# Will this change to a Trainium2 kernel pass its check?

The kernel runs 3 model parts in a row (vith, stable3, phimoe) on the 8 cores of one Trainium2 chip. It is written with Tile and Bass and kept as a source tree under src/, which a build step joins into one file. The check builds it, runs it in the instruction-level simulator with the race detector on, and compares the outputs with a reference. The source before the change passes.

## The change

~~~diff
--- a/src/common/rank0.py
+++ b/src/common/rank0.py
@@ -9,11 +9,11 @@
 class Rank0:
     def __init__(self, env):
         self.env, self.waiting = env, []
-    def publish(self, out, mine, first, tiles):
+    def publish(self, out, mine, first, tiles, col=0):
         env, (rows, width) = self.env, mine.shape
         env.arena.count += 1
         whole = env.nc.dram_tensor(f"rows_{env.arena.count}", [CORES * rows, width], BF16)
-        to = out[128 * first:128 * (first + tiles), :].rearrange("(i r b) d -> r i b d", r=CORES, b=16)
+        to = out[128 * first:128 * (first + tiles), col:col + width].rearrange("(i r b) d -> r i b d", r=CORES, b=16)
         with env.tc.collective(replica_groups=GROUPS, shared_outs=[whole[:, :]], sems=1, stream=f"rank0.{env.arena.count}") as cc:
             for arm in env.tc.SwitchCoreId([POOL], n=ARMS):
                 rank = arm.logical % CORES
--- a/src/phimoe/config.py
+++ b/src/phimoe/config.py
@@ -1,5 +1,9 @@
 TOKENS, DIM, KT = 256, 2048, 16
-EXPERTS, FF, FT, FW = 2, 448, 4, 112
+EXPERTS, FF = 2, 448
+CHUNK, CHUNKS = 64, TOKENS // 64
 EPS = 1e-6
 OWN = 32
+FT = 7
+HALVES = 2
+HALF = DIM // HALVES
 
--- a/src/phimoe/down.py
+++ /dev/null
@@ -1,17 +0,0 @@
-from src.common import mm
-from src.common.exchange import Exchange
-from src.phimoe import config as c
-def open_exchange(env):
-    env.got_moe = env.place("phimoe.got")
-    env.moves["y2"] = Exchange(env, env.got_moe)
-def run(env):
-    part = env.place("phimoe.part")
-    for i in range(2):
-        for n in range(4):
-            cols = slice(n * 512, (n + 1) * 512)
-            ps = env.bank(4 + n, [128, 512], name="down3")
-            mm.group(env, ps[:], [(env.hidT3[:, e * c.FT + f, i * 128:(i + 1) * 128], env.w_down3[e][:, f, cols])
-                                  for e in range(c.EXPERTS) for f in range(c.FT)])
-            mm.copy(env, "act" if n % 2 else "dve", part[:, i, cols], ps[:])
-    env.moves["y2"].scatter(part, "R (S b) i d -> S (R b) i d", b=16)
-
--- /dev/null
+++ b/src/phimoe/expert.py
@@ -0,0 +1,38 @@
+from concourse import mybir
+from src.common import mm, norm, turn
+from src.phimoe import config as c
+ACT = mybir.ActivationFunctionType
+def gather(env, sel, banks):
+    hT = env.place("phimoe.hT")
+    for first in range(0, c.KT, 4):
+        ps = env.bank(banks[first // 4 % len(banks)], [128, 4, 2 * c.CHUNK], name="hT3")
+        for n in range(4):
+            mm.group(env, ps[:, n, :], [(turn.features(env.h_all[:, i, :], c.KT, first + n), sel[:, i, :]) for i in range(2)])
+        for n in range(4):
+            k = first + n
+            norm.gain_bias(env, "act" if n % 2 else "dve", hT[:, k, :], ps[:, n, :], env.consts.column("phimoe_g_m", k), env.consts.column("phimoe_b_m", k))
+    return hT
+def hidden(env, e, hT, bank, copy=0):
+    nc, w = env.nc, env.w_in[e][:].rearrange("p k (j m) -> p k m j", m=c.FT)
+    ps = env.bank(bank, [128, c.FT, c.CHUNK], name="up3")
+    for m in range(c.FT):
+        mm.group(env, ps[:, m, :], [(w[:, k, m, :], hT[:, k, e * c.CHUNK:(e + 1) * c.CHUNK]) for k in range(c.KT)])
+    silu, hid = env.place("phimoe.silu", e), env.place("phimoe.hid", e + c.EXPERTS * copy)
+    for odd in range(2):
+        rows, n = slice(64 * odd, 64 * odd + 64), 4 - odd
+        nc.scalar.activation(silu[rows, 0:n, :], ps[0:64, odd::2, :], ACT.Silu)
+        nc.vector.tensor_mul(hid[rows, 0:n, :], silu[rows, 0:n, :], ps[64:128, odd::2, :])
+    return hid
+def down(env, hids, n, y, bank, engine):
+    cols = slice(n * 512, (n + 1) * 512)
+    ps = env.bank(bank, [2 * c.CHUNK, 512], name="down3")
+    for q in range(4):
+        rows = slice(0, 128 if q < 3 else 64)
+        for e, hid in enumerate(hids):
+            env.nc.tensor.matmul(ps[e * c.CHUNK:(e + 1) * c.CHUNK, :], hid[rows, q, :], env.w_down3[e][rows, q, cols], start=q == 0, stop=q == 3)
+    mm.copy(env, engine, y[:, cols], ps[:])
+def scatter(env, back, y, n, i, bank):
+    ps = env.bank(bank, [128, 512], name="back3")
+    env.nc.tensor.matmul(ps[:], back[:, i, :], y[:, n * 512:(n + 1) * 512], start=True, stop=True)
+    return ps
+
--- a/src/phimoe/hand.py
+++ b/src/phimoe/hand.py
@@ -1,25 +1,14 @@
-from src.common import mm, norm, turn
-from src.common.env import BF16, F32
+from src.common import norm
+from src.common.env import BF16
 from src.common.exchange import Exchange
 from src.phimoe import config as c
 def open_exchange(env):
-    env.hT3_all = env.place("phimoe.hT_all")
-    env.moves["hT3"] = Exchange(env, env.hT3_all)
+    env.h_all = env.place("phimoe.h_all")
+    env.moves["h"] = Exchange(env, env.h_all)
 def run(env):
-    nc, x2 = env.nc, env.y1[0][:, 0:c.DIM]
+    x2 = env.y1[0][:, 0:c.DIM]
     mean, rstd = norm.stats_of(env, [norm.pieces(x2, c.DIM, 512)], c.EPS)
-    hn, hT = env.place("phimoe.hn"), env.place("phimoe.hT")
+    hn = env.place("phimoe.hn")
     norm.normalize(env, hn[:], x2, mean, rstd)
-    pt = env.bank(0, [128, c.KT, c.OWN], BF16, "hT3")
-    for k in range(c.KT):
-        turn.block(env, pt[:, k, :], turn.features(hn, c.KT, k))
-    for k in range(c.KT):
-        norm.gain_bias(env, "act" if k % 2 else "dve", hT[:, k, :], pt[:, k, :], env.consts.column("phimoe_g_m", k), env.consts.column("phimoe_b_m", k))
-    env.moves["hT3"].gather(hT, "R p k j -> S p R k j")
-    env.gate_rows = env.place("phimoe.gate_rows")
-    for e in range(c.EXPERTS):
-        ps = env.bank(1 + e, [128, c.TOKENS], F32, "gate_row")
-        for i in range(2):
-            nc.tensor.matmul(ps[:, i * 128:(i + 1) * 128], env.gates[:, i, e:e + 1].to_broadcast([128, 128]), env.consts.ident[:], start=True, stop=True)
-        mm.copy(env, "act", env.gate_rows[:, e, :], ps[:])
+    env.moves["h"].gather(hn, "R (i b) d -> S (R b) i d", b=16)
 
--- /dev/null
+++ b/src/phimoe/layer.py
@@ -0,0 +1,37 @@
+from src.common import mm
+from src.common.exchange import Exchange
+from src.phimoe import config as c
+from src.phimoe import expert, route, spill
+def prepare(env):
+    route.slots(env, 7)
+    env.sel, env.back = route.select(env, 0, 6, 0)
+def open_exchanges(env):
+    env.got_moe = [env.place("phimoe.got", half) for half in range(c.HALVES)]
+    for half in range(c.HALVES):
+        env.moves["y2", half] = Exchange(env, env.got_moe[half])
+def run(env, filler):
+    over = env.nc.values_load(env.flag[0:1, 0:1], min_val=0, max_val=1)
+    hT = expert.gather(env, env.sel, (0, 1, 2, 3))
+    hids = [expert.hidden(env, e, hT, 4 + e) for e in range(c.EXPERTS)]
+    spill.run(env, over)
+    filler()
+    y = env.place("phimoe.y")
+    for half in range(c.HALVES):
+        part = env.place("phimoe.part", half)
+        for n in (2 * half, 2 * half + 1):
+            expert.down(env, hids, n, y, n % 2, "act")
+            for i in range(2):
+                ps = expert.scatter(env, env.back, y, n, i, 2 + (2 * n + i) % 4)
+                mm.copy(env, "act" if i else "dve", part[:, i, (n % 2) * 512:(n % 2) * 512 + 512], ps[:])
+        spill.add(env, over, part, half)
+        env.moves["y2", half].scatter(part, "R (S b) i d -> S (R b) i d", b=16)
+def reduce(env, half):
+    y2 = env.place("phimoe.y2", half)
+    for n in range(2):
+        ps, at = env.bank(2 * half + n, [c.OWN, 512], name="y2"), half * c.HALF + n * 512
+        env.nc.tensor.matmul(ps[:], env.consts.ident[0:c.OWN, 0:c.OWN], env.y1[0][:, at:at + 512], start=True, stop=False)
+        for i in range(2):
+            env.nc.tensor.matmul(ps[:], env.consts.window(i, c.OWN), env.got_moe[half][:, i, n * 512:(n + 1) * 512], start=False, stop=i == 1)
+        mm.copy(env, "act" if n else "dve", y2[:, n * 512:(n + 1) * 512], ps[:])
+    return y2
+
--- a/src/phimoe/load.py
+++ b/src/phimoe/load.py
@@ -2,19 +2,14 @@
 from src.phimoe import config as c
 from src.vith.load import rows_of
 PACKET = 2048
-def _experts(env, name):
-    ws = [env.place("phimoe." + name, e) for e in range(c.EXPERTS)]
-    return ws, [Load(w, (w[:], rows_of(env.ins["phimoe_" + name][e, :, :])), packet=PACKET) for e, w in enumerate(ws)]
-def gate(env):
-    env.w_gate, loads = _experts(env, "w_gate")
-    return loads
-def up(env):
-    env.w_up3, loads = _experts(env, "w_up")
-    return loads
+def up(env, e):
+    w = env.w_in[e] = env.place(f"phimoe.w_in.{e}")
+    return [Load(w, *((w[:, :, n * c.FF:(n + 1) * c.FF], rows_of(env.ins["phimoe_" + name][e, :, :])) for n, name in enumerate(("w_gate", "w_up"))))]
 def down(env):
     env.w_down3 = [env.place("phimoe.w_down", e) for e in range(c.EXPERTS)]
-    rows = [env.ins["phimoe_w_down"][e, :, :].rearrange("(k p) d -> k p d", p=c.FW) for e in range(c.EXPERTS)]
-    return [Load(w, *((w[:, f, :], rows[e][f, :, :]) for f in range(c.FT)), packet=PACKET) for e, w in enumerate(env.w_down3)]
+    rows = [env.ins["phimoe_w_down"][e, :, :].rearrange("(j m) d -> m j d", m=c.FT) for e in range(c.EXPERTS)]
+    return [Load(w, *((w[64 * (m % 2):64 * (m % 2) + 64, m // 2, :], rows[e][m, :, :]) for m in range(c.FT)), packet=PACKET)
+            for e, w in enumerate(env.w_down3)]
 def gates(env):
     g = env.gates = env.place("phimoe.gates")
     return [Load(g, (g[:], env.ins["phimoe_gates"][:, :].rearrange("(i p) e -> p i e", p=128)))]
--- a/src/phimoe/plan.py
+++ b/src/phimoe/plan.py
@@ -1,20 +1,30 @@
+from concourse import mybir
 from src.common.arena import Buf
 from src.common.env import BF16, F32, P
 from src.phimoe import config as c
+SLOTS = c.EXPERTS * c.CHUNK
 BUFFERS = (
-    Buf("phimoe.w_gate", (P, c.KT, c.FF), BF16, "vith.up.z", "phimoe.up", c.EXPERTS),
-    Buf("phimoe.w_up", (P, c.KT, c.FF), BF16, "stable3.qkv", "phimoe.up", c.EXPERTS),
-    Buf("phimoe.w_down", (c.FW, c.FT, c.DIM), BF16, "stable3.attn", "phimoe.down", c.EXPERTS),
-    Buf("phimoe.gates", (P, 2, c.EXPERTS), BF16, "start", "phimoe.up"),
-    Buf("phimoe.gate_rows", (P, c.EXPERTS, c.TOKENS), BF16, "phimoe.hand", "phimoe.up"),
+    Buf("phimoe.w_in.0", (P, c.KT, 2 * c.FF), BF16, "vith.up.z", "phimoe.up"),
+    Buf("phimoe.w_in.1", (P, c.KT, 2 * c.FF), BF16, "stable3.qkv", "phimoe.up"),
+    Buf("phimoe.w_down", (P, 4, c.DIM), BF16, "stable3.attn", "phimoe.down", c.EXPERTS),
+    Buf("phimoe.gates", (P, 2, c.EXPERTS), BF16, "start", "phimoe.down"),
+    Buf("phimoe.route", (P, 6, 2, c.EXPERTS), F32, "vith.up.z", "phimoe.down"),
+    Buf("phimoe.upper", (P, P), BF16, "start", "vith.down.z"),
+    Buf("phimoe.all_ones", (P, P), BF16, "start", "vith.down.z"),
+    Buf("phimoe.iota", (P, c.CHUNK), F32, "start", "phimoe.down"),
+    Buf("phimoe.sel", (P, 2, SLOTS), BF16, "vith.up.z", "phimoe.down", 2),
+    Buf("phimoe.spread", (P, 2, SLOTS), BF16, "vith.up.z", "phimoe.down"),
+    Buf("phimoe.back", (SLOTS, 2, P), BF16, "vith.up.z", "phimoe.down", 2),
+    Buf("phimoe.flag", (1, 1), mybir.dt.int32, "vith.up.z", "phimoe.down"),
     Buf("phimoe.hn", (c.OWN, c.DIM), BF16, "phimoe.hand", "phimoe.hand"),
-    Buf("phimoe.hT", (P, c.KT, c.OWN), BF16, "phimoe.hand", "phimoe.hand"),
-    Buf("phimoe.hT_all", (P, 8, c.KT, c.OWN), BF16, "stable3.first", "phimoe.up"),
-    Buf("phimoe.silu", (c.FW, c.TOKENS), F32, "phimoe.up", "phimoe.up", 2),
-    Buf("phimoe.hid", (c.FW, c.TOKENS), F32, "phimoe.up", "phimoe.up", 2),
-    Buf("phimoe.hidT", (c.FW, c.EXPERTS * c.FT, c.TOKENS), BF16, "phimoe.up", "phimoe.down"),
-    Buf("phimoe.part", (P, 2, c.DIM), BF16, "phimoe.down", "phimoe.reduce"),
-    Buf("phimoe.got", (P, 2, c.DIM), BF16, "phimoe.hand", "phimoe.reduce"),
-    Buf("phimoe.y2", (c.OWN, c.DIM), BF16, "phimoe.reduce", "phimoe.reduce"),
+    Buf("phimoe.h_all", (P, 2, c.DIM), BF16, "stable3.first", "phimoe.down"),
+    Buf("phimoe.hT", (P, c.KT, SLOTS), BF16, "phimoe.up", "phimoe.down"),
+    Buf("phimoe.silu", (P, 4, c.CHUNK), F32, "phimoe.up", "phimoe.down", c.EXPERTS),
+    Buf("phimoe.hid", (P, 4, c.CHUNK), BF16, "phimoe.up", "phimoe.down", 2 * c.EXPERTS),
+    Buf("phimoe.y", (SLOTS, c.DIM), BF16, "phimoe.up", "phimoe.down"),
+    Buf("phimoe.extra", (P, 2, c.DIM), BF16, "phimoe.up", "phimoe.down"),
+    Buf("phimoe.part", (P, 2, c.HALF), BF16, "phimoe.down", "phimoe.reduce", c.HALVES),
+    Buf("phimoe.got", (P, 2, c.HALF), BF16, "phimoe.hand", "phimoe.reduce", c.HALVES),
+    Buf("phimoe.y2", (c.OWN, c.HALF), BF16, "phimoe.reduce", "phimoe.reduce", c.HALVES),
 )
 
--- a/src/phimoe/reduce.py
+++ /dev/null
@@ -1,12 +0,0 @@
-from src.common import mm
-from src.phimoe import config as c
-def run(env):
-    y2 = env.place("phimoe.y2")
-    for n in range(4):
-        cols, ps = slice(n * 512, (n + 1) * 512), env.bank(n, [c.OWN, 512], name="y2")
-        env.nc.tensor.matmul(ps[:], env.consts.ident[0:c.OWN, 0:c.OWN], env.y1[0][:, cols], start=True, stop=False)
-        for i in range(2):
-            env.nc.tensor.matmul(ps[:], env.consts.window(i, c.OWN), env.got_moe[:, i, cols], start=False, stop=i == 1)
-        mm.copy(env, "act" if n % 2 else "dve", y2[:, cols], ps[:])
-    return y2
-
--- /dev/null
+++ b/src/phimoe/route.py
@@ -0,0 +1,44 @@
+from concourse import mybir
+from src.common import mm, turn
+from src.common.env import BF16, F32
+from src.phimoe import config as c
+OP = mybir.AluOpType
+AX = mybir.AxisListType
+GATE, MASK, POS, SLOT, TOTAL = range(5)
+def constants(env):
+    nc = env.nc
+    env.upper, env.all_ones, env.iota = env.place("phimoe.upper"), env.place("phimoe.all_ones"), env.place("phimoe.iota")
+    nc.gpsimd.memset(env.all_ones[:], 1.0)
+    nc.gpsimd.affine_select(out=env.upper[:], in_=env.all_ones[:], compare_op=OP.is_ge, fill=0.0, base=0, pattern=[[1, 128]], channel_multiplier=-1)
+    nc.gpsimd.iota(env.iota[:], pattern=[[1, c.CHUNK]], base=0, channel_multiplier=0, allow_small_or_imprecise_dtypes=True)
+def slots(env, bank):
+    nc, r = env.nc, env.place("phimoe.route")
+    env.route = r
+    mask = env.small.tile([128, 2, c.EXPERTS], BF16, name="gate_mask")
+    nc.vector.tensor_copy(r[:, GATE], env.gates[:])
+    nc.vector.tensor_scalar(r[:, MASK], r[:, GATE], 0.0, None, OP.not_equal)
+    nc.vector.tensor_copy(mask[:], r[:, MASK])
+    ps = env.bank(bank, [128, 3, c.EXPERTS], F32, "route")
+    for i in range(2):
+        mm.group(env, ps[:, i, :], [(env.upper[:], mask[:, i, :])] + [(env.all_ones[:], mask[:, x, :]) for x in range(i)])
+    mm.group(env, ps[:, 2, :], [(env.all_ones[:], mask[:, i, :]) for i in range(2)])
+    nc.vector.tensor_scalar_add(r[:, SLOT], ps[:, 0:2, :], -1.0)
+    most = env.small.tile([128, 1], F32, name="most")
+    nc.vector.tensor_reduce(most[:], ps[:, 2, :], axis=AX.X, op=OP.max)
+    env.flag = env.place("phimoe.flag")
+    nc.vector.tensor_scalar(env.flag[:], most[0:1, :], float(c.CHUNK), None, OP.is_gt)
+def select(env, chunk, bank, copy):
+    nc, r = env.nc, env.route
+    at = env.small.tile([128, 2, c.EXPERTS], F32, name="chunk_slot")
+    nc.vector.tensor_scalar_add(at[:], r[:, SLOT], float(-c.CHUNK * chunk))
+    sel, spread, back = env.place("phimoe.sel", copy), env.place("phimoe.spread"), env.place("phimoe.back", copy)
+    pt = env.bank(bank, [2 * c.CHUNK, 2, 128], BF16, "back")
+    for i in range(2):
+        for e in range(c.EXPERTS):
+            cols, one = slice(e * c.CHUNK, (e + 1) * c.CHUNK), slice(e, e + 1)
+            nc.vector.tensor_scalar(sel[:, i, cols], env.iota[:], at[:, i, one], r[:, MASK, i, one], OP.is_equal, OP.mult)
+            nc.vector.tensor_scalar_mul(spread[:, i, cols], sel[:, i, cols], r[:, GATE, i, one])
+        turn.block(env, pt[:, i, :], spread[:, i, :])
+    mm.copy(env, "dve", back[:], pt[:])
+    return sel, back
+
--- /dev/null
+++ b/src/phimoe/spill.py
@@ -0,0 +1,22 @@
+from src.phimoe import config as c
+from src.phimoe import expert, route
+def run(env, over):
+    env.extra = env.place("phimoe.extra")
+    with env.tc.If(over > 0, preferred_fallthrough_block=False, name="spill"):
+        for chunk in range(1, c.CHUNKS):
+            sel, back = route.select(env, chunk, 7, 1)
+            hT = expert.gather(env, sel, (2, 3))
+            hids = [expert.hidden(env, e, hT, 4 + e, 1) for e in range(c.EXPERTS)]
+            y = env.place("phimoe.y")
+            for n in range(4):
+                expert.down(env, hids, n, y, 6, "dve")
+                for i in range(2):
+                    ps, out = expert.scatter(env, back, y, n, i, 7), env.extra[:, i, n * 512:(n + 1) * 512]
+                    if chunk == 1:
+                        env.nc.vector.tensor_copy(out, ps[:])
+                    else:
+                        env.nc.vector.tensor_add(out, out, ps[:])
+def add(env, over, part, half):
+    with env.tc.If(over > 0, preferred_fallthrough_block=False, name="spill_add"):
+        env.nc.vector.tensor_add(part[:], part[:], env.extra[:, :, half * c.HALF:(half + 1) * c.HALF])
+
--- a/src/phimoe/up.py
+++ /dev/null
@@ -1,19 +0,0 @@
-from concourse import mybir
-from src.common import mm
-from src.phimoe import config as c
-ACT = mybir.ActivationFunctionType
-def run(env):
-    nc = env.nc
-    env.hidT3 = env.place("phimoe.hidT")
-    for e in range(c.EXPERTS):
-        for f in range(c.FT):
-            n, cols = e * c.FT + f, slice(f * c.FW, (f + 1) * c.FW)
-            ps = env.bank(n % 4, [c.FW, 2, c.TOKENS], name="up3")
-            for m, w in enumerate((env.w_gate[e], env.w_up3[e])):
-                mm.group(env, ps[:, m, :], [(w[:, k, cols], env.hT3_all[:, :, k, :]) for k in range(c.KT)])
-            silu, hid = env.place("phimoe.silu", n % 2), env.place("phimoe.hid", n % 2)
-            nc.scalar.activation(silu[:], ps[:, 0, :], ACT.Silu)
-            nc.vector.tensor_mul(hid[:], silu[:], ps[:, 1, :])
-            nc.vector.tensor_mul(env.hidT3[:, n, :].rearrange("p (i r b) -> p r i b", i=2, r=8), hid[:].rearrange("p (r i b) -> p r i b", r=8, i=2),
-                                 env.gate_rows[0:c.FW, e, :].rearrange("p (i r b) -> p r i b", i=2, r=8))
-
--- a/src/schedule.py
+++ b/src/schedule.py
@@ -5,7 +5,7 @@
 from src.common.consts import Consts
 from src.common.rank0 import Rank0
 from src.common.stream import Stream
-from src.phimoe import down as moe_down, hand as moe_hand, load as moe_load, plan as moe_plan, reduce as moe_reduce, up as moe_up
+from src.phimoe import config as mc, hand as moe_hand, layer as moe, load as moe_load, plan as moe_plan, route
 from src.stable3 import fold, hand as lm_hand, layer, load as lm_load, oproj as lm_oproj, plan as lm_plan, reduce as lm_reduce
 from src.vith import attn, config as c, down, front, ln2, load, oproj, plan, reduce, up
 PE, ACT, DVE, POOL = (getattr(mybir.EngineType, name) for name in ("PE", "Activation", "DVE", "Pool"))
@@ -19,7 +19,7 @@
     env.arena = Arena(sbuf, psum, bufs, SBUF_BYTES)
     print("arena peak", env.arena.peak)
     env.stream, env.rank0, env.moves = Stream(env), Rank0(env), {}
-    env.x1, env.x1_parts, env.h2T_all, env.hidT, env.got, env.y0, env.got_mix, env.got3 = {}, {}, {}, {}, {}, {}, {}, {}
+    env.x1, env.x1_parts, env.h2T_all, env.hidT, env.got, env.y0, env.got_mix, env.got3, env.w_in = {}, {}, {}, {}, {}, {}, {}, {}, {}
     with tc.manual_schedule(engines={PE, ACT, DVE, POOL}):
         begin(env)
         vith(env)
@@ -38,6 +38,7 @@
         attn.open_exchange(env, g)
     k.rest()
     k.make_columns(1)
+    route.constants(env)
     fold.columns(env)
 def vith(env):
     front.run(env)
@@ -56,11 +57,12 @@
     oproj.piece(env, c.R, 1)
     oproj.piece(env, c.R, 2)
     h2 = ln2.normalize(env, c.R)
-    env.stream.start(moe_load.gate(env))
+    env.stream.start(moe_load.up(env, 0))
     up.run(env, c.Z, [lambda: ln2.turned(env, c.R, h2), lambda: ln2.keep(env, c.R)], fold.weight_steps(env))
     lm_hand.open_exchanges(env)
     down.open_exchanges(env, c.R)
     layer.begin(env)
+    moe.prepare(env)
     sums = reduce.Reduce(env, c.Z, (0, 1, 2))
     down.run(env, c.Z, [lambda m=m: sums.begin(m) for m in range(3)])
     up.run(env, c.R)
@@ -69,7 +71,7 @@
     lm_hand.run(env, env.y0[c.Z], 6)
     down.run(env, c.R)
 def stable3(env):
-    env.stream.start(moe_load.up(env))
+    env.stream.start(moe_load.up(env, 1))
     lm_oproj.open_exchanges(env, 0)
     moe_hand.open_exchange(env)
     env.rank0.publish(env.outs[0], env.y0[c.Z], 2, 4)
@@ -80,16 +82,15 @@
     lm_reduce.run(env, env.y0[c.Z], 0, (0, 1, 2, 3))
     layer.second_oproj(env, 0)
     moe_hand.run(env)
-    moe_down.open_exchange(env)
+    moe.open_exchanges(env)
     env.rank0.publish(env.outs[0], env.y0[c.R], 0, 2)
     layer.second_oproj(env, 1)
 def phimoe(env):
-    moe_up.run(env)
     env.rank0.publish(env.outs[1], env.y1[0], 0, 2)
-    lm_reduce.run(env, env.y0[c.Z], 1, (4, 5, 6, 7))
-    moe_down.run(env)
+    moe.run(env, lambda: lm_reduce.run(env, env.y0[c.Z], 1, (4, 5, 6, 7)))
     env.rank0.publish(env.outs[1], env.y1[1], 2, 2)
     env.rank0.store()
-    env.rank0.publish(env.outs[2], moe_reduce.run(env), 0, 2)
+    for half in range(mc.HALVES):
+        env.rank0.publish(env.outs[2], moe.reduce(env, half), 0, 2, half * mc.HALF)
     env.rank0.store()
 
~~~

## Review

The change replaces the phimoe layer with routed chunks, a conditional spill and split exchanges. How does the arena in src/common/arena.py assign addresses and free buffers, and what does its place method check or wait for?

~~~text
$ cat -n src/common/arena.py | sed -n '1,63p'
1	import random
2	from dataclasses import dataclass
3	from concourse import mybir
4	from src.common import clock
5	BANK = 2048
6	GRAIN = 64
7	@dataclass(frozen=True)
8	class Buf:
9	    name: str
10	    shape: tuple
11	    dtype: object
12	    first: str
13	    last: str
14	    copies: int = 1
15	    @property
16	    def bytes(self):
17	        n = mybir.dt.size(self.dtype)
18	        for d in self.shape[1:]:
19	            n *= d
20	        return -(-n // GRAIN) * GRAIN
21	    @property
22	    def life(self):
23	        return clock.at(self.first), clock.at(self.last)
24	def _fit(bufs):
25	    placed, offsets = [], {}
26	    for b in bufs:
27	        size, (lo, hi) = b.bytes * b.copies, b.life
28	        assert lo <= hi, f"{b.name}: lives backwards"
29	        at = 0
30	        for o, n in sorted((o, n) for o, n, (s, e) in placed if s <= hi and lo <= e):
31	            if at + size <= o:
32	                break
33	            at = max(at, o + n)
34	        placed.append((at, size, (lo, hi)))
35	        offsets[b.name] = at
36	    return offsets, max(o + n for o, n, _ in placed)
37	def solve(bufs, limit):
38	    rng = random.Random(1)
39	    by_size = sorted(bufs, key=lambda b: (-b.bytes * b.copies, b.name))
40	    best = _fit(by_size)
41	    for _ in range(400):
42	        if best[1] <= limit:
43	            break
44	        best = min(best, _fit(sorted(by_size, key=lambda b: -b.bytes * b.copies * rng.uniform(0.5, 2))), key=lambda f: f[1])
45	    assert best[1] <= limit, f"the buffers need {best[1]} bytes of {limit}"
46	    return best
47	class Arena:
48	    def __init__(self, sbuf, psum, bufs, limit):
49	        self.sbuf, self.psum = sbuf, psum
50	        self.bufs = {b.name: b for b in bufs}
51	        assert len(self.bufs) == len(bufs), "two buffers of one name"
52	        self.offsets, self.peak = solve(bufs, limit)
53	        self.count = 0
54	    def place(self, name, copy=0):
55	        b = self.bufs[name]
56	        assert 0 <= copy < b.copies
57	        self.count += 1
58	        label = f"{name.replace('.', '_')}_{self.count}"
59	        return self.sbuf.tile(list(b.shape), b.dtype, name=label, tag=label, offset=self.offsets[name] + copy * b.bytes)
60	    def bank(self, first, shape, dtype, name="ps"):
61	        self.count += 1
62	        label = f"{name}_{self.count}"
63	        return self.psum.tile(list(shape), dtype, name=label, tag=label, offset=first * BANK)
~~~

The lines answered: src/common/arena.py line 30 lets buffers share bytes when their lives do not overlap. In which order does src/schedule.py run the phases, and which size and pools does it give to the arena?

~~~text
$ cat -n src/schedule.py | sed -n '1,80p'
1	import concourse.bass as bass
2	from concourse import mybir
3	from src.common import attend, consts
4	from src.common.arena import Arena
5	from src.common.consts import Consts
6	from src.common.rank0 import Rank0
7	from src.common.stream import Stream
8	from src.phimoe import down as moe_down, hand as moe_hand, load as moe_load, plan as moe_plan, reduce as moe_reduce, up as moe_up
9	from src.stable3 import fold, hand as lm_hand, layer, load as lm_load, oproj as lm_oproj, plan as lm_plan, reduce as lm_reduce
10	from src.vith import attn, config as c, down, front, ln2, load, oproj, plan, reduce, up
11	PE, ACT, DVE, POOL = (getattr(mybir.EngineType, name) for name in ("PE", "Activation", "DVE", "Pool"))
12	SBUF_BYTES = 205 * 1024
13	def run(env, stack):
14	    tc, nc = env.tc, env.nc
15	    bufs = consts.BUFFERS + plan.BUFFERS + lm_plan.BUFFERS + moe_plan.BUFFERS
16	    sbuf = stack.enter_context(tc.tile_pool(name="arena", bufs=1))
17	    psum = stack.enter_context(tc.tile_pool(name="banks", bufs=1, space=bass.MemoryType.PSUM))
18	    env.small = stack.enter_context(tc.tile_pool(name="small", bufs=4))
19	    env.arena = Arena(sbuf, psum, bufs, SBUF_BYTES)
20	    print("arena peak", env.arena.peak)
21	    env.stream, env.rank0, env.moves = Stream(env), Rank0(env), {}
22	    env.x1, env.x1_parts, env.h2T_all, env.hidT, env.got, env.y0, env.got_mix, env.got3 = {}, {}, {}, {}, {}, {}, {}, {}
23	    with tc.manual_schedule(engines={PE, ACT, DVE, POOL}):
24	        begin(env)
25	        vith(env)
26	        stable3(env)
27	        phimoe(env)
28	def begin(env):
29	    env.consts = k = Consts(env)
30	    env.stream.start([k.columns_load(0)] + load.first(env) + [k.columns_load(1)] + lm_load.qkv(env) + load.rest(env) + lm_load.rest(env)
31	                     + moe_load.gates(env))
32	    load.own_rows(env)
33	    env.qkT = env.place("vith.qkT")
34	    attend.pad(env, env.qkT, 2)
35	    k.make_columns(0)
36	    front.begin(env)
37	    for g in c.GROUPS:
38	        attn.open_exchange(env, g)
39	    k.rest()
40	    k.make_columns(1)
41	    fold.columns(env)
42	def vith(env):
43	    front.run(env)
44	    for g in c.GROUPS:
45	        ln2.open_exchanges(env, g)
46	    attn.run(env, fold.Bias(env, (attend.MIX, *attend.WEIGHTS)).steps())
47	    for g in c.GROUPS:
48	        oproj.begin(env, g)
49	    for n in range(3):
50	        oproj.piece(env, c.Z, n)
51	    down.open_exchanges(env, c.Z)
52	    h2 = ln2.normalize(env, c.Z)
53	    oproj.piece(env, c.R, 0)
54	    ln2.turned(env, c.Z, h2)
55	    ln2.keep(env, c.Z)
56	    oproj.piece(env, c.R, 1)
57	    oproj.piece(env, c.R, 2)
58	    h2 = ln2.normalize(env, c.R)
59	    env.stream.start(moe_load.gate(env))
60	    up.run(env, c.Z, [lambda: ln2.turned(env, c.R, h2), lambda: ln2.keep(env, c.R)], fold.weight_steps(env))
61	    lm_hand.open_exchanges(env)
62	    down.open_exchanges(env, c.R)
63	    layer.begin(env)
64	    sums = reduce.Reduce(env, c.Z, (0, 1, 2))
65	    down.run(env, c.Z, [lambda m=m: sums.begin(m) for m in range(3)])
66	    up.run(env, c.R)
67	    for m in range(3):
68	        sums.finish(m)
69	    lm_hand.run(env, env.y0[c.Z], 6)
70	    down.run(env, c.R)
71	def stable3(env):
72	    env.stream.start(moe_load.up(env))
73	    lm_oproj.open_exchanges(env, 0)
74	    moe_hand.open_exchange(env)
75	    env.rank0.publish(env.outs[0], env.y0[c.Z], 2, 4)
76	    layer.first_half(env, reduce.Reduce(env, c.R, (6, 7, 6)).all)
77	    env.stream.start(moe_load.down(env))
78	    lm_oproj.open_exchanges(env, 1)
79	    layer.second_half(env)
80	    lm_reduce.run(env, env.y0[c.Z], 0, (0, 1, 2, 3))
~~~

src/schedule.py puts PE, ACT, DVE and POOL under manual order. What does the small module clock contain in full?

~~~text
$ grep -rnE . src/common/clock.py
1:STAGES = (
2:    "start",
3:    "vith.qkv", "vith.attn.z", "vith.attn.r",
4:    "vith.oproj.z", "vith.ln2.z", "vith.oproj.r", "vith.ln2.r",
5:    "vith.up.z", "vith.down.z", "vith.up.r", "vith.reduce.z", "stable3.hand", "vith.down.r",
6:    "stable3.qkv", "stable3.first", "stable3.attn", "phimoe.hand",
7:    "phimoe.up", "stable3.reduce", "phimoe.down", "phimoe.reduce",
8:    "end",
9:)
10:def at(stage):
11:    return STAGES.index(stage)
~~~

Clock lines 2 to 8 order the stages. How does Stream.start wait for a load of several pieces and guard its semaphores?

~~~text
$ cat -n src/common/stream.py | sed -n '1,16p'
1	class Load:
2	    def __init__(self, tile, *pieces, queue="sync", packet=None):
3	        self.tile, self.pieces, self.queue, self.packet = tile, pieces, queue, packet
4	class Stream:
5	    def __init__(self, env):
6	        self.env, self.sections = env, 0
7	    def start(self, loads):
8	        env, done = self.env, {}
9	        self.sections += 1
10	        queues = {"sync": env.nc.sync, "act": env.nc.scalar}
11	        with env.tc.tile_critical(name=f"stream{self.sections}", done=done):
12	            for n, load in enumerate(loads):
13	                sem = env.tc.alloc_semaphore(f"load_{self.sections}_{n}")
14	                for dst, src in load.pieces:
15	                    queues[load.queue].dma_start(out=dst, in_=src, max_dma_last_dim=load.packet).then_inc(sem, 16)
16	                done[(sem, 16 * len(load.pieces))] = [load.tile]
~~~

Stream lines 11 to 16 answered: one semaphore per load, counted 16 per piece, so the two pieces of w_in make 32. Hazards: gates read earlier than before, wrong lives of tiles, the If joins and partition offsets. What does src/common/consts.py place, and until which stage?

~~~text
$ cat -n src/common/consts.py | sed -n '1,80p'
1	from concourse import mybir
2	from src.common.arena import Buf
3	from src.common.env import BF16, F32, P
4	from src.common.stream import Load
5	OP = mybir.AluOpType
6	MASKED = -1.0e30
7	COLUMNS = (
8	    ("vith_g_a", 10), ("vith_b_a", 10), ("vith_g_m", 10), ("vith_b_m", 10), ("vith_b_up", 5),
9	    ("stable3_g_a", 20), ("stable3_b_a", 20), ("phimoe_g_m", 16), ("phimoe_b_m", 16),
10	)
11	WIDTH = sum(n for _, n in COLUMNS)
12	SEL, EARLY = 48, 2
13	BUFFERS = (
14	    Buf("ident", (P, P), BF16, "start", "end"),
15	    Buf("neg_ident", (P, P), BF16, "start", "stable3.attn"),
16	    Buf("ones", (1, P), BF16, "start", "end"),
17	    Buf("neg_half", (P, 1), F32, "start", "end"),
18	    Buf("sel", (P, 2 * SEL + 16), BF16, "start", "end"),
19	    Buf("mask_tr", (P, P), BF16, "start", "stable3.attn"),
20	    Buf("mask_rt", (P, P), BF16, "start", "stable3.attn"),
21	    Buf("raw", (P, WIDTH), BF16, "start", "vith.attn.z", 2),
22	    Buf("columns", (P, WIDTH), F32, "start", "end"),
23	    Buf("strips", (P, P), BF16, "start", "stable3.first"),
24	)
25	class Consts:
26	    raw = {}
27	    def __init__(self, env):
28	        nc, self.env = env.nc, env
29	        self.ident = env.place("ident")
30	        nc.gpsimd.memset(self.ident[:], 0.0)
31	        self._ones_at(self.ident[:], [0])
32	        self.neg_half, self.ones = env.place("neg_half"), env.place("ones")
33	        nc.gpsimd.memset(self.neg_half[:], -0.5)
34	        nc.gpsimd.memset(self.ones[:], 1.0)
35	        self.columns = env.place("columns")
36	    def rest(self):
37	        env, nc = self.env, self.env.nc
38	        self.neg_ident = env.place("neg_ident")
39	        nc.gpsimd.tensor_scalar_mul(self.neg_ident[:], self.ident[:], -1.0)
40	        self.sel = env.place("sel")
41	        nc.gpsimd.memset(self.sel[:], 0.0)
42	        self._ones_at(self.sel[:, SEL:SEL + 16], [16 * r for r in range(8)])
43	        self.mask_tr = self._mask(env.place("mask_tr"), 1, -1)
44	        self.mask_rt = self._mask(env.place("mask_rt"), -1, 1)
45	        self.strips = env.place("strips")
46	        nc.gpsimd.memset(self.strips[:], 0.0)
47	        for p in range(0, P, 32):
48	            nc.gpsimd.memset(self.strips[p:p + 1, :], 1.0)
49	    def _ones_at(self, ap, firsts):
50	        for first in firsts:
51	            self.env.nc.gpsimd.affine_select(out=ap, in_=ap, compare_op=OP.not_equal, fill=1.0, base=-first,
52	                                             pattern=[[-1, ap.shape[1]]], channel_multiplier=1)
53	    def _mask(self, tile, rows, cols):
54	        self.env.nc.gpsimd.memset(tile[:], 0.0)
55	        self.env.nc.gpsimd.affine_select(out=tile[:], in_=tile[:], compare_op=OP.is_ge, fill=MASKED, base=0,
56	                                         pattern=[[cols, P]], channel_multiplier=rows)
57	        return tile
58	    def window(self, index, width):
59	        return self.sel[:, SEL - 16 * index:SEL - 16 * index + width]
60	    def columns_load(self, part):
61	        raw, at, pieces = self.env.place("raw", part), 0, []
62	        for n, (name, tiles) in enumerate(COLUMNS):
63	            vector, cols = self.env.ins[name][:], raw[:, at:at + tiles]
64	            at += tiles
65	            if (n >= EARLY) != part:
66	                continue
67	            if name.startswith("stable3"):
68	                pieces.append((cols.rearrange("p (h k) -> p h k", h=2), vector.rearrange("(h p k) -> p h k", h=2, p=P)))
69	            else:
70	                pieces.append((cols, vector.rearrange("(p k) -> p k", p=P)))
71	        self.raw[part] = raw
72	        return Load(raw, *pieces, queue="act")
73	    def make_columns(self, part):
74	        first = sum(tiles for _, tiles in COLUMNS[:EARLY])
75	        cols = slice(first, WIDTH) if part else slice(0, first)
76	        self.env.nc.gpsimd.tensor_copy(self.columns[:, cols], self.raw[part][:, cols])
77	    def first_column(self, name):
78	        at = 0
79	        for other, n in COLUMNS:
80	            if other == name:
~~~

Consts lines 13 to 24 gave lives: all tiles there end at stages before phimoe or at end, and sel stays to end. Hazard of lives: which first and last stages does src/stable3/plan.py declare for the tiles that second_oproj and lm_reduce still read?

~~~text
$ cat -n src/stable3/plan.py | sed -n '1,28p'
1	from src.common.arena import Buf
2	from src.common.env import BF16, F32, P
3	from src.stable3 import config as c
4	BUFFERS = (
5	    Buf("stable3.w_lo", (P, 3, c.KT, c.WIDTH), BF16, "start", "stable3.first"),
6	    Buf("stable3.w_hi", (P, 3, c.KT, c.WIDTH), BF16, "start", "vith.down.z"),
7	    Buf("stable3.b_cols", (P, 2 * c.KT, 32), BF16, "start", "vith.qkv"),
8	    Buf("stable3.bias", (P, 3 * c.WIDTH), BF16, "start", "stable3.first"),
9	    Buf("stable3.w_o", (P, 3, c.DIM), BF16, "start", "phimoe.hand"),
10	    Buf("stable3.trig", (P, 2, c.TILES, c.ROPE), BF16, "start", "stable3.first"),
11	    Buf("stable3.zn", (c.OWN, c.HALF), BF16, "stable3.hand", "stable3.hand"),
12	    Buf("stable3.zT", (P, c.KT // 2, c.OWN), BF16, "stable3.hand", "stable3.hand", 2),
13	    Buf("stable3.zT_all", (P, 8, c.KT // 2, c.OWN), BF16, "vith.up.z", "stable3.qkv", 2),
14	    Buf("stable3.hT", (P, c.KT, P), BF16, "stable3.hand", "stable3.first", c.TILES),
15	    Buf("stable3.qk", (P, 2 * c.HEADS, c.HD), BF16, "stable3.qkv", "stable3.first", 4),
16	    Buf("stable3.turned", (P, 4, 2 * c.HEADS, c.ROPE), BF16, "stable3.qkv", "stable3.first", 2),
17	    Buf("stable3.v", (P, c.TILES, c.HEADS, c.HD + 1), BF16, "vith.down.z", "stable3.attn"),
18	    Buf("stable3.qkT", (P, 2 * c.HEADS, c.TOKENS), BF16, "vith.down.z", "stable3.attn"),
19	    Buf("stable3.pT", (P, c.HEADS, c.PT[-1]), BF16, "stable3.first", "stable3.attn"),
20	    Buf("stable3.mix", (P, c.WIDTH), BF16, "stable3.first", "stable3.attn", 2),
21	    Buf("stable3.mixT", (P, 3, c.TOKENS), BF16, "vith.down.z", "phimoe.hand"),
22	    Buf("stable3.part.0", (P, 2, c.DIM // 2), BF16, "stable3.first", "phimoe.hand", 2),
23	    Buf("stable3.got.0", (P, 2, c.DIM // 2), BF16, "vith.up.r", "phimoe.hand", 2),
24	    Buf("stable3.part.1", (P, 2, c.DIM // 2), BF16, "stable3.attn", "stable3.reduce", 2),
25	    Buf("stable3.got.1", (P, 2, c.DIM // 2), BF16, "stable3.attn", "stable3.reduce", 2),
26	    Buf("stable3.y1.0", (32, c.DIM), BF16, "phimoe.hand", "phimoe.reduce"),
27	    Buf("stable3.y1.1", (32, c.DIM), BF16, "stable3.reduce", "phimoe.reduce"),
28	)
~~~

Which lives and sizes does src/vith/plan.py declare, to work out the addresses?

~~~text
$ cat -n src/vith/plan.py | sed -n '1,42p'
1	from src.common.arena import Buf
2	from src.common.env import BF16, P
3	from src.vith import config as c
4	ONCE = (
5	    Buf("vith.x", (P, c.DIM), BF16, "start", "vith.qkv", 6),
6	    Buf("vith.xn", (P, c.DIM), BF16, "vith.qkv", "vith.qkv", 4),
7	    Buf("vith.hT", (P, c.KT, c.TOKENS), BF16, "vith.qkv", "vith.qkv"),
8	    Buf("vith.w_qkv", (P, 3, c.KT, 160), BF16, "start", "vith.qkv"),
9	    Buf("vith.b_qkv", (1, c.QKV), BF16, "start", "vith.qkv"),
10	    Buf("vith.qk", (P, 320), BF16, "vith.qkv", "vith.qkv", 3),
11	    Buf("vith.v", (P, c.TILES, c.HEADS, c.HD + 1), BF16, "vith.qkv", "vith.attn.r"),
12	    Buf("vith.qkT", (P, 4, c.TOKENS), BF16, "start", "vith.attn.r"),
13	    Buf("vith.mix", (P, 160), BF16, "vith.attn.z", "vith.attn.r", 3),
14	    Buf("vith.w_oA", (P, 8, c.DIM), BF16, "start", "vith.oproj.r"),
15	    Buf("vith.w_oB", (P, 2, c.DIM), BF16, "start", "vith.oproj.r"),
16	    Buf("vith.b_o", (1, c.DIM), BF16, "start", "vith.oproj.r"),
17	    Buf("vith.b_down", (1, c.DIM), BF16, "start", "stable3.first"),
18	    Buf("vith.w_up", (P, c.KT, c.FF), BF16, "start", "vith.up.r"),
19	    Buf("vith.w_down", (P, c.FT, c.DIM), BF16, "start", "vith.down.r"),
20	)
21	def _group(g):
22	    def at(stage):
23	        return "stable3.first" if (stage, g) == ("reduce", c.R) else f"vith.{stage}.{g.name}"
24	    last = "stable3.reduce" if g is c.Z else at("reduce")
25	    return (
26	        Buf(g.buf("pT"), (P, c.HEADS, c.TILES, g.tokens), BF16, "vith.attn.z", at("attn")),
27	        Buf(g.buf("mixA"), (P, 8, g.own), BF16, at("attn"), at("oproj")),
28	        Buf(g.buf("mixB"), (32, 8, g.own), BF16, at("attn"), at("oproj")),
29	        Buf(g.buf("gotA"), (P, 8, g.own), BF16, "start", at("oproj")),
30	        Buf(g.buf("gotB"), (P, 2, g.own), BF16, "start", at("oproj")),
31	        Buf(g.buf("x_own"), (g.own, c.DIM), BF16, "start", at("oproj")),
32	        Buf(g.buf("x1_hi"), (g.own, c.DIM), BF16, at("oproj"), at("reduce")),
33	        Buf(g.buf("x1_lo"), (g.own, c.DIM), BF16, at("oproj"), at("reduce")),
34	        Buf(g.buf("h2"), (g.own, c.DIM), BF16, at("ln2"), at("ln2")),
35	        Buf(g.buf("h2T"), (P, c.KT // 2, g.own), BF16, at("ln2"), at("ln2"), 2),
36	        Buf(g.buf("h2T_all"), (P, 8, c.KT // 2, g.own), BF16, "vith.attn.z", at("up"), 2),
37	        Buf(g.buf("hidT"), (P, c.FT, g.tokens), BF16, at("up"), at("down")),
38	        Buf(g.buf("part"), (P, g.tiles, 512), BF16, at("down"), at("reduce"), 3),
39	        Buf(g.buf("got"), (P, g.tiles, 512), BF16, "vith.ln2.z", at("reduce"), 3),
40	        Buf(g.buf("y0"), (g.own, c.DIM), BF16, "vith.ln2.r", last),
41	    )
42	BUFFERS = ONCE + _group(c.Z) + _group(c.R)
~~~

The vith plan lists lives whose last stages range from vith.qkv to stable3.reduce, and no size in it alone decides the sharing. What do the docs say of a tile with an explicit offset that overlaps another tile, of its release, and of tiles that are placed or read inside tc.If?

~~~text
$ grep -rnE 'offset=|overlap|tc\.If|fallthrough|released? |values_load|manual_schedule' docs
(library or docs, not printed)
~~~

Which rules in docs/trainium-docs/programming-models/02-tile.md cover control flow and blocks left with tiles still held?

~~~text
$ cat -n docs/trainium-docs/programming-models/02-tile.md | sed -n '44,122p'
(library or docs, not printed)
~~~

Line 48 of 02-tile.md has the first write of a tile placed by offset wait for the last use of the tiles written before it on those bytes; line 63 refuses a write inside an If on the bytes of a tile that was filled before the If and is used in it. What do the docs state on PE row and column tiles, start flags in a shared bank and operands at different partition starts?

~~~text
$ grep -rnE 'tile_position|start=True|zero region|row tiles?\b|[^a-z](same|different) (start|base|starting) partition|start(ing)? partition' docs
(library or docs, not printed)
~~~

The docs matches let an output start at partition 64 of PSUM (01-tensor-engine.md line 431) and say that accumulation groups of one bank do not disturb each other when their quadrants differ (02-psum.md line 156); the comparison of start partitions in 02-vector-engine.md line 357 concerns SBUF inputs. New hazard: vith/plan.py lines 23, 24 and 40 end y0 of group R at stable3.first, while the schedule publishes it after the new exchanges open. Which sizes does src/vith/config.py set, to find its address?

~~~text
$ cat -n src/vith/config.py | sed -n '1,27p'
1	from dataclasses import dataclass
2	TOKENS, DIM = 768, 1280
3	TILES, KT = TOKENS // 128, DIM // 128
4	HEADS, HD = 2, 80
5	QKV = 3 * HEADS * HD
6	FF, FT = 640, 5
7	EPS, SCALE = 1e-6, 0.111803399
8	@dataclass(frozen=True)
9	class Group:
10	    name: str
11	    first: int
12	    tiles: int
13	    @property
14	    def own(self):
15	        return 16 * self.tiles
16	    @property
17	    def tokens(self):
18	        return 128 * self.tiles
19	    @property
20	    def cols(self):
21	        return slice(128 * self.first, 128 * (self.first + self.tiles))
22	    def buf(self, name):
23	        return f"vith.{name}.{self.name}"
24	Z, R = Group("z", 2, 4), Group("r", 0, 2)
25	GROUPS = (Z, R)
26	def cuts(width=DIM, step=512):
27	    return [(c, min(step, width - c)) for c in range(0, width, step)]
~~~

Which sizes does src/stable3/config.py set for the terms in the stable3 plan, to complete the list of byte counts for the address of y0 of group R?

~~~text
$ cat -n src/stable3/config.py | sed -n '1,8p'
1	TOKENS, DIM, HALF = 512, 2560, 1280
2	TILES, KT = 4, HALF // 128
3	HEADS, HD, ROPE = 4, 80, 10
4	WIDTH = HEADS * HD
5	EPS, SCALE = 1e-6, 0.111803399
6	OWN = 64
7	MIX = ((0, 128), (128, 128), (256, 64))
8	PT = (0, 512, 896, 1152, 1280)
~~~

The vith and stable3 configs gave the sizes of their terms. Worked with the first-fit rule of arena.py lines 27 to 33, the order by size ends y0 of group Z at 211776 of 209920, so the random orders of lines 42 to 44 decide the addresses. Open hazards are the random arena fit and the address of y0 of group R, published after its declared life; the values_load engines and the gather pattern are unproved. Does the changed kernel pass?

## Verdict

1. The change routes tokens into 64-slot chunks, adds three If blocks (the spill and one spill_add per half), gathers rows instead of hT and halves the last exchange.
2. Indices: exchange rows (R b) with column i match the gates layout and window. Both w_in halves and w_down use feature 7j+m, so hid and w_down rows agree. CHUNKS is 4, which covers 256 tokens.
3. PSUM: the groups at partitions 0 and 64 lie in different quadrants (02-psum.md lines 14 and 156); the comparison of start partitions in 02-vector-engine.md line 357 concerns SBUF inputs, and each tensor_mul of hidden has one.
4. If blocks: 02-tile.md line 63 refuses a write inside on the bytes of a tile that was filled before the If and is used in it. h_all, w_down, route and iota live to phimoe.down and w_in to phimoe.up, apart from hT, y and extra.
5. Gates: stream.py lines 11 to 16 load them in the first section, and the gates tile starts at start, so prepare likely gets them.
6. Open: at vith.down.z the live buffers total about 199104 of 209920 bytes; the order by size overflows (y0.z ends at 211776), so arena.py lines 42 to 44 must find a random fit. It likely does.
7. Open: y0.r ends at stable3.first but is published later; sharing bytes with got.1, y1.0 or phimoe.got could leave one of these tiles waiting for that later publish. This weighs most, yet no overlap is shown. Likely outcome: passes.

Forecast: passes.

## The check

~~~text
tile_stack_vith_stable3_phimoe.py: 42 modules, 1400 lines
Relative error of output 0 in the simulator: 3.463e-03
Relative error of output 1 in the simulator: 5.075e-03
Relative error of output 2 in the simulator: 6.137e-03
1 passed
~~~

## What the pass rests on

The check passed, with relative errors of 3.463e-03, 5.075e-03 and 6.137e-03, so the open address hazards did not fire. The hid tiles made before the spill are read after it, while the spill makes its own. Which lines of src/phimoe/expert.py choose the copy of hid for the two callers?

~~~text
$ cat -n src/phimoe/expert.py | sed -n '1,38p'
1	from concourse import mybir
2	from src.common import mm, norm, turn
3	from src.phimoe import config as c
4	ACT = mybir.ActivationFunctionType
5	def gather(env, sel, banks):
6	    hT = env.place("phimoe.hT")
7	    for first in range(0, c.KT, 4):
8	        ps = env.bank(banks[first // 4 % len(banks)], [128, 4, 2 * c.CHUNK], name="hT3")
9	        for n in range(4):
10	            mm.group(env, ps[:, n, :], [(turn.features(env.h_all[:, i, :], c.KT, first + n), sel[:, i, :]) for i in range(2)])
11	        for n in range(4):
12	            k = first + n
13	            norm.gain_bias(env, "act" if n % 2 else "dve", hT[:, k, :], ps[:, n, :], env.consts.column("phimoe_g_m", k), env.consts.column("phimoe_b_m", k))
14	    return hT
15	def hidden(env, e, hT, bank, copy=0):
16	    nc, w = env.nc, env.w_in[e][:].rearrange("p k (j m) -> p k m j", m=c.FT)
17	    ps = env.bank(bank, [128, c.FT, c.CHUNK], name="up3")
18	    for m in range(c.FT):
19	        mm.group(env, ps[:, m, :], [(w[:, k, m, :], hT[:, k, e * c.CHUNK:(e + 1) * c.CHUNK]) for k in range(c.KT)])
20	    silu, hid = env.place("phimoe.silu", e), env.place("phimoe.hid", e + c.EXPERTS * copy)
21	    for odd in range(2):
22	        rows, n = slice(64 * odd, 64 * odd + 64), 4 - odd
23	        nc.scalar.activation(silu[rows, 0:n, :], ps[0:64, odd::2, :], ACT.Silu)
24	        nc.vector.tensor_mul(hid[rows, 0:n, :], silu[rows, 0:n, :], ps[64:128, odd::2, :])
25	    return hid
26	def down(env, hids, n, y, bank, engine):
27	    cols = slice(n * 512, (n + 1) * 512)
28	    ps = env.bank(bank, [2 * c.CHUNK, 512], name="down3")
29	    for q in range(4):
30	        rows = slice(0, 128 if q < 3 else 64)
31	        for e, hid in enumerate(hids):
32	            env.nc.tensor.matmul(ps[e * c.CHUNK:(e + 1) * c.CHUNK, :], hid[rows, q, :], env.w_down3[e][rows, q, cols], start=q == 0, stop=q == 3)
33	    mm.copy(env, engine, y[:, cols], ps[:])
34	def scatter(env, back, y, n, i, bank):
35	    ps = env.bank(bank, [128, 512], name="back3")
36	    env.nc.tensor.matmul(ps[:], back[:, i, :], y[:, n * 512:(n + 1) * 512], start=True, stop=True)
37	    return ps
~~~

In which order does src/phimoe/layer.py make the first hid tiles, run the spill and read those tiles again in expert.down?

~~~text
$ cat -n src/phimoe/layer.py | sed -n '1,37p'
1	from src.common import mm
2	from src.common.exchange import Exchange
3	from src.phimoe import config as c
4	from src.phimoe import expert, route, spill
5	def prepare(env):
6	    route.slots(env, 7)
7	    env.sel, env.back = route.select(env, 0, 6, 0)
8	def open_exchanges(env):
9	    env.got_moe = [env.place("phimoe.got", half) for half in range(c.HALVES)]
10	    for half in range(c.HALVES):
11	        env.moves["y2", half] = Exchange(env, env.got_moe[half])
12	def run(env, filler):
13	    over = env.nc.values_load(env.flag[0:1, 0:1], min_val=0, max_val=1)
14	    hT = expert.gather(env, env.sel, (0, 1, 2, 3))
15	    hids = [expert.hidden(env, e, hT, 4 + e) for e in range(c.EXPERTS)]
16	    spill.run(env, over)
17	    filler()
18	    y = env.place("phimoe.y")
19	    for half in range(c.HALVES):
20	        part = env.place("phimoe.part", half)
21	        for n in (2 * half, 2 * half + 1):
22	            expert.down(env, hids, n, y, n % 2, "act")
23	            for i in range(2):
24	                ps = expert.scatter(env, env.back, y, n, i, 2 + (2 * n + i) % 4)
25	                mm.copy(env, "act" if i else "dve", part[:, i, (n % 2) * 512:(n % 2) * 512 + 512], ps[:])
26	        spill.add(env, over, part, half)
27	        env.moves["y2", half].scatter(part, "R (S b) i d -> S (R b) i d", b=16)
28	def reduce(env, half):
29	    y2 = env.place("phimoe.y2", half)
30	    for n in range(2):
31	        ps, at = env.bank(2 * half + n, [c.OWN, 512], name="y2"), half * c.HALF + n * 512
32	        env.nc.tensor.matmul(ps[:], env.consts.ident[0:c.OWN, 0:c.OWN], env.y1[0][:, at:at + 512], start=True, stop=False)
33	        for i in range(2):
34	            env.nc.tensor.matmul(ps[:], env.consts.window(i, c.OWN), env.got_moe[half][:, i, n * 512:(n + 1) * 512], start=False, stop=i == 1)
35	        mm.copy(env, "act" if n else "dve", y2[:, n * 512:(n + 1) * 512], ps[:])
36	    return y2
~~~

Line 20 of expert.py gives the spill copies 2 and 3 of hid; lines 15 and 22 of layer.py fill copies 0 and 1 before the spill and read them after it. Does the kernel still build if the spill places its hid tiles on the bytes of copies 0 and 1?

The term c.EXPERTS * copy in line 20 of src/phimoe/expert.py keeps the hid tiles of the spill off the bytes of the first chunk's hid tiles, which layer.py line 15 fills before the If and line 22 reads after it. Without the term both lie on copies 0 and 1. The first write to hid inside the If must then wait for the last read of the earlier tile, which follows the same If in the manual order of PE. That is a cycle, so Tile's scheduler should refuse the build with a deadlock.

~~~diff
--- a/src/phimoe/expert.py
+++ b/src/phimoe/expert.py
@@ -17,7 +17,7 @@
     ps = env.bank(bank, [128, c.FT, c.CHUNK], name="up3")
     for m in range(c.FT):
         mm.group(env, ps[:, m, :], [(w[:, k, m, :], hT[:, k, e * c.CHUNK:(e + 1) * c.CHUNK]) for k in range(c.KT)])
-    silu, hid = env.place("phimoe.silu", e), env.place("phimoe.hid", e + c.EXPERTS * copy)
+    silu, hid = env.place("phimoe.silu", e), env.place("phimoe.hid", e)
     for odd in range(2):
         rows, n = slice(64 * odd, 64 * odd + 64), 4 - odd
         nc.scalar.activation(silu[rows, 0:n, :], ps[0:64, odd::2, :], ACT.Silu)
~~~

Deadlock at the build is likely: Tile's scheduler should report a hid tile written inside the spill If waiting for the release of the first chunk's hid tile on the same bytes, and no core should run.

~~~text
tile_stack_vith_stable3_phimoe.py: 42 modules, 1400 lines
E   concourse.bass_interp.DeadlockException: Deadlock detected!
E   Tile phimoe_hid_360_3199 (needed by I-3014, BassTileConditionalBlock from src/phimoe/spill.py:5) is waiting for a slot of tag 'phimoe_hid_360' (without tag= or offset=, a tile's tag is its name) of pool 'arena' (bufs=1); live tiles on the bytes of that tag's free slots: phimoe_hid_344_2889.
E   If tiles on the same bytes must be live at the same time, give one of them other bytes, for example with offset= or a larger ring window.
Core 0 deadlocked waiting for tile slot phimoe_hid_360_3199 (space=SB, bytes=65536, tag=Some("phimoe_hid_360_arena_95")) in I-3014
(cores stuck: [0]; every core's waits and its program are in check.log)
1 failed
~~~

## Why

Line 15 of src/phimoe/layer.py fills the first chunk's phimoe.hid tiles, line 16 runs the spill, and line 22 reads those tiles afterwards. Line 20 of src/phimoe/expert.py gives the spill copies 2 and 3 of phimoe.hid, and with that the changed kernel passed. Without the term c.EXPERTS * copy, Tile's scheduler reported a deadlock at the build: phimoe_hid_360, needed by the conditional block from src/phimoe/spill.py line 5, waited on the bytes of the live phimoe_hid_344, whose reader comes after that block. The runs isolate this choice alone, not the second copy of phimoe.back or the arena's addresses.

In both versions that passed, no hid tile written inside an If shared bytes with a hid tile filled before that If and read after it; the version that shared them failed to build.

Read before the verdict: src/common/arena.py:1-63, src/schedule.py:1-80, src/common/stream.py:1-16, src/common/consts.py:1-80, src/stable3/plan.py:1-28, src/vith/plan.py:1-42, docs/trainium-docs/programming-models/02-tile.md:44-122, src/vith/config.py:1-27, src/stable3/config.py:1-8.
